# Will this change to a Trainium2 kernel pass its check?

The kernel runs 3 model parts in a row (whispe, codegen350, persimmon) on the 8 cores of one Trainium2 chip. It is written with Tile and Bass and kept as a source tree under src/, which a build step joins into one file. The check builds it, runs it in the instruction-level simulator with the race detector on, and compares the outputs with a reference. The source before the change passes.

## The change

~~~diff
--- a/src/common/ownnorm.py
+++ b/src/common/ownnorm.py
@@ -13,12 +13,13 @@
     @property
     def r(self):
         return slice(*self.rows)
-def dve_stats(k, o):
+def dve_stats(k, o, halves=(0, 1)):
     st = k.t[o.scratch + "_st"]
-    k.dve.wait_ge(k.s["ln_x"], 2 * o.u + 1)
-    k.dve.bn_stats(st[o.r, 0:6], k.bank[o.x[0]][o.r, :])
-    k.dve.wait_ge(k.s["ln_x"], 2 * o.u + 2)
-    k.dve.bn_stats(st[o.r, 6:12], k.bank[o.x[1]][o.r, :]).then_inc(k.s["ln_st"], 1)
+    for i in halves:
+        k.dve.wait_ge(k.s["ln_x"], 2 * o.u + 1 + i)
+        stats = k.dve.bn_stats(st[o.r, 6 * i:6 * i + 6], k.bank[o.x[i]][o.r, :])
+        if i:
+            stats.then_inc(k.s["ln_st"], 1)
 def dve_moments(k, o):
     mv, ve = k.t[o.scratch + "_mv"], k.t[o.scratch + "_ve"]
     k.dve.wait_ge(k.s["ln_st"], o.u + 1)
--- a/src/common/softmax.py
+++ b/src/common/softmax.py
@@ -5,9 +5,10 @@
     return tuple(f"{c.p}_{x}" for x in COUNTS)
 def first_run(c, b):
     return sum(len(r) for r in c.runs[:b])
-def pe_scores(k, c, n):
+def pe_scores(k, c, n, part=slice(None)):
     m, count = c.tiles[n], len(c.pieces[n])
-    for r, (h, k0, k1) in enumerate(c.pieces[n]):
+    for r in range(count)[part]:
+        h, k0, k1 = c.pieces[n][r]
         i = count * n + r
         if i >= len(c.sbanks):
             k.pe.wait_ge(k.s[c.p + "_mx"], i - len(c.sbanks) + 1)
--- a/src/persimmon/up.py
+++ b/src/persimmon/up.py
@@ -2,17 +2,25 @@
 from src.common.types import ACT, ALU
 from src.persimmon.config import HIDDEN
 BANKS = (6, 7, 4, 5)
-SEMS = ("u3_gb", "u3_mm", "u3_rl", "u3_sq")
+ON_ACT = (1, 3, 5, 7)
+SEMS = ("u3_gb", "u3_ga", "u3_mm", "u3_rl", "u3_sq")
 REMOTE = ("r_e6a", "r_e6b")
-def dve_gain(k):
-    vf, g, b = k.t["vf"], COL["persimmon_g_m"], COL["persimmon_b_m"]
-    for c in range(8):
-        if c % 4 == 0:
-            k.dve.wait_ge(k.s["r_e6" + "ab"[c // 4]], 16)
-        src = k.t["nall3"][:, :, c, :].rearrange("p r (m i) -> p m r i", m=2)
-        for n in (c, 8 + c):
-            out = k.t["hT3"][:, n].rearrange("p (m r i) -> p m r i", m=2, r=8)
-            k.dve.tensor_scalar(out, src, vf[:, g + n:g + n + 1], vf[:, b + n:b + n + 1], ALU.mult, ALU.add).then_inc(k.s["u3_gb"], 1)
+def _ends(k, c, s):
+    vf, n = k.t["vf"], 8 * s + c
+    src = k.t["nall3"][:, :, c, :].rearrange("p r (m i) -> p m r i", m=2)
+    out = k.t["hT3"][:, n].rearrange("p (m r i) -> p m r i", m=2, r=8)
+    g, b = COL["persimmon_g_m"] + n, COL["persimmon_b_m"] + n
+    return out, src, vf[:, g:g + 1], vf[:, b:b + 1]
+def gain(k, c):
+    if c % 4 == 0:
+        k.dve.wait_ge(k.s["r_e6" + "ab"[c // 4]], 16)
+    for s in (0,) if c in ON_ACT else (0, 1):
+        out, src, g, b = _ends(k, c, s)
+        k.dve.tensor_scalar(out, src, g, b, ALU.mult, ALU.add).then_inc(k.s["u3_gb"], 1)
+def act_gain(k, c):
+    k.act.wait_ge(k.s["r_e6" + "ab"[c // 4]], 16)
+    out, src, g, b = _ends(k, c, 1)
+    k.act.activation(out, src, ACT.Identity, bias=b, scale=g).then_inc(k.s["u3_ga"], 1)
 def pe(k, tile):
     out = k.bank[BANKS[tile % 4]][:, 0:256]
     if tile == 0:
@@ -25,8 +33,10 @@
         k.pe.wait_ge(k.s["u3_sq"], tile - 3)
     for x in range(16):
         n = 8 * (x % 2) + x // 2
-        if tile == 0:
-            k.pe.wait_ge(k.s["u3_gb"], x + 1)
+        if tile == 0 and x % 2 and x // 2 in ON_ACT:
+            k.pe.wait_ge(k.s["u3_ga"], ON_ACT.index(x // 2) + 1)
+        elif tile == 0:
+            k.pe.wait_ge(k.s["u3_gb"], x + 1 - (x + 1) // 4)
         mm = k.pe.matmul(out, k.t[f"wu3{n // 4}"][:, n % 4, tile::HIDDEN], k.t["hT3"][:, n], start=x == 0, stop=x == 15)
     mm.then_inc(k.s["u3_mm"], 1)
 def act_relu(k, tile):
--- a/src/schedule/first.py
+++ b/src/schedule/first.py
@@ -36,8 +36,8 @@
         n1.pool_rstd(k, m)
     consts.pool_shape(k)
     o1.pool_deal(k, 0)
+    own.pool_rstd(k, o1.NORM[0])
     o1.pool_deal(k, 1)
-    own.pool_rstd(k, o1.NORM[0])
     own.pool_gather_halves(k, o1.NORM[0], "e20", "hall10")
     consts.pool_columns(k)
     own.pool_rstd(k, o1.NORM[1])
@@ -73,10 +73,11 @@
     q1.dve_values(k, 1)
     a1.dve_blocks(k)
     u0, u1 = o1.NORM
+    own.dve_stats(k, u0, (0,))
     a1.dve_norm(k, 4)
+    own.dve_stats(k, u0, (1,))
+    own.dve_moments(k, u0)
     a1.dve_norm(k, 5)
-    own.dve_stats(k, u0)
-    own.dve_moments(k, u0)
     own.dve_scale(k, u0)
     own.dve_lift(k, u0)
     o1.dve_low(k, 0)
@@ -119,8 +120,8 @@
     a1.act_blocks(k)
     u0, u1 = o1.NORM
     a1.act_lift(k, 4)
+    own.act_keep(k, u0)
     a1.act_lift(k, 5)
-    own.act_keep(k, u0)
     own.act_scale(k, u0)
     own.act_lift(k, u0)
     for i in (0, 1):
@@ -167,15 +168,21 @@
     k.pe.wait_ge(k.s["q1_ev"], 8)
     k.pe.wait_ge(k.s["q1_pad"], 5)
     a1.pe_blocks(k)
-    a1.pe_logits(k)
-    o1.pe_open(k, 0)
+    k.pe.wait_ge(k.s["a1_mx"], 24)
+    for a in range(6):
+        a1.pe_logits(k, a)
+        if a in (1, 3):
+            o1.pe_open(k, 0, a // 2)
+        else:
+            warm.pe(k, 1, 2)
+    o1.pe_half(k, 0, 0)
     a1.pe_mix(k, 4)
+    o1.pe_half(k, 0, 1)
     a1.pe_turn(k, 4)
-    o1.pe_half(k, 0, 0)
     a1.pe_mix(k, 5)
+    for i in (0, 1):
+        o1.pe_open(k, 1, i)
     a1.pe_turn(k, 5)
-    o1.pe_half(k, 0, 1)
-    o1.pe_open(k, 1)
     o1.pe_half(k, 1, 0)
     own.pe_turn(k, o1.NORM[0])
     o1.pe_half(k, 1, 1)
@@ -235,14 +242,17 @@
     a2.pe_first_scores(k)
     k.pe.wait_ge(k.s["da"], 6)
     k.pe.wait_ge(k.s["db"], 6)
-    mlp.pe_up(k, m2.FFN, 2)
+    mlp.pe_up(k, m2.FFN, 2, 0)
     a2.pe_rows(k, 0)
-    for a in range(4):
-        a2.pe_logits(k, 0, a)
-        if a in (1, 3):
-            a2.pe_scores(k, 2 + a // 2)
+    a2.pe_scores(k, 2)
+    mlp.pe_up(k, m2.FFN, 2, 1)
+    a2.pe_logits(k, 0, 0)
+    a2.pe_scores(k, 3)
+    a2.pe_logits(k, 0, 1)
+    mlp.pe_up(k, m2.FFN, 3, 0)
+    a2.pe_logits(k, 0, 2)
+    a2.pe_logits(k, 0, 3)
     a2.pe_rows(k, 1)
-    mlp.pe_up(k, m2.FFN, 3, 0)
     a2.pe_mix(k, 0)
     for a in (0, 1):
         a2.pe_logits(k, 1, a)
@@ -252,9 +262,10 @@
     a2.pe_turn(k, 1)
     for n in (2, 3):
         a2.pe_mix(k, n)
+        warm.pe(k, 1, 2)
         a2.pe_turn(k, n)
     k.pe.wait_ge(k.s["w7"], 16)
-    k.pe.wait_ge(k.s["a2_lf"], 4)
+    k.pe.wait_ge(k.s["a2_lf"], 2)
     for q in (6, 7):
         m2.pe_down(k, q)
 def emit(k, loads):
--- a/src/schedule/second.py
+++ b/src/schedule/second.py
@@ -15,40 +15,43 @@
     for j in (1, 0):
         f2.pool_collect(k, j)
 def dve(k):
-    for q in (8, 9):
-        mlp.dve_part(k, q, m2.PIECES[q][1][1])
+    mlp.dve_part(k, 8, m2.PIECES[8][1][1])
     own.dve_stats(k, f2.HAND3)
     own.dve_moments(k, f2.HAND3)
     own.dve_scale(k, f2.HAND3)
+    mlp.dve_part(k, 9, m2.PIECES[9][1][1])
     own.dve_lift(k, f2.HAND3)
     f1.dve_rows(k)
     f2.dve_rows(k)
-    u3.dve_gain(k)
+    for c in range(8):
+        u3.gain(k, c)
     for tile in range(8):
         u3.dve_square(k, tile)
 def act(k):
-    for q in (8, 9):
-        mlp.act_part(k, q, m2.PIECES[q][1][0])
+    mlp.act_part(k, 8, m2.PIECES[8][1][0])
     own.act_keep(k, f2.HAND3)
     own.act_scale(k, f2.HAND3)
+    mlp.act_part(k, 9, m2.PIECES[9][1][0])
     own.act_lift(k, f2.HAND3)
     f1.act_rows(k)
     f2.act_rows(k)
+    for c in u3.ON_ACT:
+        u3.act_gain(k, c)
     for tile in range(8):
         u3.act_relu(k, tile)
 def pe(k):
-    for q in (8, 9):
-        m2.pe_down(k, q)
+    m2.pe_down(k, 8)
     f2.pe_residual(k, 1)
     f2.pe_sum(k, 1)
+    m2.pe_down(k, 9)
+    own.pe_turn(k, f2.HAND3)
     k.pe.wait_ge(k.s["da"], 10)
     k.pe.wait_ge(k.s["db"], 10)
     f1.pe_residual(k, 1)
     f1.pe_sum(k, 1)
-    own.pe_turn(k, f2.HAND3)
     f2.pe_residual(k, 0)
     f2.pe_sum(k, 0)
-    warm.pe(k, 8, 1)
+    warm.pe(k, 4, 1)
     for tile in range(8):
         u3.pe(k, tile)
 def emit(k, loads):
--- a/src/whispe/attention.py
+++ b/src/whispe/attention.py
@@ -10,12 +10,15 @@
     for b in (0, 1):
         sm.pe_scores(k, C, 2 * b + 2)
         sm.pe_rows(k, C, b)
+        if b == 0:
+            warm.pe(k, 1, 5)
+        sm.pe_scores(k, C, 2 * b + 3, slice(0, 2))
         for a in range(6):
             sm.pe_logits(k, C, b, a)
-            if b and a == 1:
-                sm.pe_mix(k, C, 0)
-            if a == 2:
-                sm.pe_scores(k, C, 2 * b + 3)
+            if a == 1:
+                sm.pe_scores(k, C, 2 * b + 3, slice(2, 4))
+                if b:
+                    sm.pe_mix(k, C, 0)
             if b and a == 3:
                 sm.pe_turn(k, C, 0)
                 sm.pe_mix(k, C, 1)
@@ -25,11 +28,8 @@
         if n == 2:
             sm.pe_rows(k, C, 2)
         sm.pe_turn(k, C, n)
-def pe_logits(k):
-    k.pe.wait_ge(k.s["a1_mx"], 24)
-    for a in range(6):
-        sm.pe_logits(k, C, 2, a)
-        warm.pe(k, 1, 2)
+def pe_logits(k, a):
+    sm.pe_logits(k, C, 2, a)
 def pe_mix(k, n):
     sm.pe_mix(k, C, n)
 def pe_turn(k, n):
--- a/src/whispe/outproj.py
+++ b/src/whispe/outproj.py
@@ -13,17 +13,15 @@
 def pool_deal(k, g):
     k.pool.wait_ge(k.s["a1_lf"], 6 if g else 4)
     deal(k, f"e1{g}", k.t[f"mixR1{g}"][:], k.t[f"mixT1{g}"][:])
-def pe_open(k, g):
-    r = slice(*ROWS[g])
-    if g == 0:
+def pe_open(k, g, i):
+    r, out, cols = slice(*ROWS[g]), k.bank[4 * g + i], slice(512 * i, 512 * i + 512)
+    if g == 0 and i == 0:
         k.pe.wait_ge(k.s["xo"], 48)
         k.pe.wait_ge(k.s["c_ld1"], 16 * 6)
-    else:
+    if g == 1 and i == 0:
         k.pe.wait_ge(k.s["a1_ex"], 18)
-    for i in (0, 1):
-        out, cols = k.bank[4 * g + i][r, :], slice(512 * i, 512 * i + 512)
-        k.pe.matmul(out, k.t["ones"][0:1, 0:OWN[g]], k.t["bo"][:, cols], start=True, stop=False)
-        k.pe.matmul(out, k.t["ident"][0:r.stop, r], k.t["xo"][0:r.stop, cols], start=False, stop=False)
+    k.pe.matmul(out[r, :], k.t["ones"][0:1, 0:OWN[g]], k.t["bo"][:, cols], start=True, stop=False)
+    k.pe.matmul(out[r, :], k.t["ident"][0:r.stop, r], k.t["xo"][0:r.stop, cols], start=False, stop=False)
 def pe_half(k, g, i):
     r, cols = slice(*ROWS[g]), slice(512 * i, 512 * i + 512)
     if g == 0 and i == 0:
@@ -34,10 +32,6 @@
     for c in range(8):
         mm = k.pe.matmul(k.bank[4 * g + i][r, :], k.t[f"mixR1{g}"][:, c], k.t[f"wo1{c // 4}"][:, c % 4, cols], start=False, stop=c == 7)
     mm.then_inc(k.s["ln_x"], 1)
-def pe(k, g):
-    pe_open(k, g)
-    pe_half(k, g, 0)
-    pe_half(k, g, 1)
 def dve_low(k, g):
     r = slice(*ROWS[g])
     k.dve.wait_ge(k.s["ln_nc"], g + 1)
~~~

## Review

The diff moves own.dve_stats, dve_moments, dve_scale and act_keep, act_scale between the two mlp parts in src/schedule/second.py, and moves own.pe_turn on PE. The helper file src/common/ownnorm.py is named by the first hunk. Which semaphores do these helpers wait on, and which thresholds do they use?

~~~text
$ cat -n src/common/ownnorm.py | sed -n '1,80p'
1	from typing import NamedTuple
2	from src.common.exchange import gather
3	from src.common.types import ACT, ALU, BF, EPS
4	SEMS = ("ln_x", "ln_st", "ln_ag", "ln_ve", "ln_pw", "ln_hi", "ln_nb", "ln_na", "ln_nc", "ln_tp", "ln_ea", "ln_eb", "ln_lo")
5	class Own(NamedTuple):
6	    u: int
7	    rows: tuple
8	    x: tuple
9	    turned: tuple
10	    keep: str
11	    own: str
12	    scratch: str
13	    @property
14	    def r(self):
15	        return slice(*self.rows)
16	def dve_stats(k, o):
17	    st = k.t[o.scratch + "_st"]
18	    k.dve.wait_ge(k.s["ln_x"], 2 * o.u + 1)
19	    k.dve.bn_stats(st[o.r, 0:6], k.bank[o.x[0]][o.r, :])
20	    k.dve.wait_ge(k.s["ln_x"], 2 * o.u + 2)
21	    k.dve.bn_stats(st[o.r, 6:12], k.bank[o.x[1]][o.r, :]).then_inc(k.s["ln_st"], 1)
22	def dve_moments(k, o):
23	    mv, ve = k.t[o.scratch + "_mv"], k.t[o.scratch + "_ve"]
24	    k.dve.wait_ge(k.s["ln_st"], o.u + 1)
25	    k.dve.bn_aggr(mv[o.r], k.t[o.scratch + "_st"][o.r]).then_inc(k.s["ln_ag"], 1)
26	    k.dve.wait_ge(k.s["ln_ag"], o.u + 1)
27	    k.dve.tensor_scalar_add(ve[o.r, 0:1], mv[o.r, 1:2], EPS).then_inc(k.s["ln_ve"], 1)
28	def pool_rstd(k, o):
29	    k.pool.wait_ge(k.s["ln_ve"], o.u + 1)
30	    rs, ve = k.t[o.scratch + "_rs"], k.t[o.scratch + "_ve"]
31	    k.pool.tensor_tensor(rs[o.r, 0:1], ve[o.r, 0:1], k.t["half"][o.r, 0:1], ALU.pow).then_inc(k.s["ln_pw"], 1)
32	def act_keep(k, o):
33	    k.act.wait_ge(k.s["ln_st"], o.u + 1)
34	    for i in (0, 1):
35	        k.act.copy(k.t[o.keep][o.r, 512 * i:512 * i + 512], k.bank[o.x[i]][o.r, :]).then_inc(k.s["ln_hi"], 1)
36	def dve_scale(k, o):
37	    mv, rs, nb = (k.t[o.scratch + x] for x in ("_mv", "_rs", "_nb"))
38	    k.dve.wait_ge(k.s["ln_pw"], o.u + 1)
39	    k.dve.tensor_scalar(nb[o.r, 0:1], mv[o.r, 0:1], rs[o.r, 0:1], -1.0, ALU.mult, ALU.mult).then_inc(k.s["ln_nb"], 1)
40	    k.dve.wait_ge(k.s["ln_hi"], 2 * o.u + 1)
41	    k.dve.tensor_scalar(k.t[o.scratch + "_n"][o.r, 0:512], k.bank[o.x[0]][o.r, :], mv[o.r, 0:1], rs[o.r, 0:1], ALU.subtract, ALU.mult).then_inc(k.s["ln_na"], 1)
42	def act_scale(k, o):
43	    if o.u:
44	        k.act.wait_ge(k.s["ln_tp"], 2 * o.u)
45	    k.act.wait_ge(k.s["ln_nb"], o.u + 1)
46	    rs, nb = k.t[o.scratch + "_rs"], k.t[o.scratch + "_nb"]
47	    k.act.activation(k.t[o.scratch + "_n"][o.r, 512:1024], k.bank[o.x[1]][o.r, :], ACT.Identity, bias=nb[o.r, 0:1], scale=rs[o.r, 0:1]).then_inc(k.s["ln_nc"], 1)
48	def pe_turn(k, o):
49	    k.pe.wait_ge(k.s["ln_na"], o.u + 1)
50	    k.pe.wait_ge(k.s["ln_nc"], o.u + 1)
51	    n, ng = k.t[o.scratch + "_n"], o.rows[1] - o.rows[0]
52	    for c in range(8):
53	        out = k.bank[o.turned[c // 4]][:].bitcast(BF)[:, ng * (c % 4):ng * (c % 4) + ng]
54	        tp = k.pe.transpose(out, n[o.r, c::8], k.t["ident"][o.r, o.r])
55	        if c % 4 == 3:
56	            tp.then_inc(k.s["ln_tp"], 1)
57	def act_lift(k, o):
58	    ng = o.rows[1] - o.rows[0]
59	    k.act.wait_ge(k.s["ln_tp"], 2 * o.u + 1)
60	    src = k.bank[o.turned[0]][:].bitcast(BF)[:, 0:4 * ng].rearrange("p (c t) -> p c t", c=4)
61	    k.act.copy(k.t[o.own][:, 0:4], src).then_inc(k.s["ln_ea"], 1)
62	def dve_lift(k, o):
63	    ng = o.rows[1] - o.rows[0]
64	    k.dve.wait_ge(k.s["ln_tp"], 2 * o.u + 2)
65	    src = k.bank[o.turned[1]][:].bitcast(BF)[:, 0:4 * ng].rearrange("p (c t) -> p c t", c=4)
66	    k.dve.tensor_copy(k.t[o.own][:, 4:8], src).then_inc(k.s["ln_eb"], 1)
67	def pool_gather(k, o, name, hall):
68	    k.pool.wait_ge(k.s["ln_ea"], o.u + 1)
69	    k.pool.wait_ge(k.s["ln_eb"], o.u + 1)
70	    gather(k, name, k.t[hall][:].rearrange("p r c t -> p r (c t)"), k.t[o.own][:].rearrange("p c t -> p (c t)"))
71	def pool_gather_halves(k, o, name, hall):
72	    n = 4 * (o.rows[1] - o.rows[0])
73	    dst, src = k.t[hall][:].rearrange("p r c t -> p r (c t)"), k.t[o.own][:].rearrange("p c t -> p (c t)")
74	    for half, lifted in enumerate(("ln_ea", "ln_eb")):
75	        k.pool.wait_ge(k.s[lifted], o.u + 1)
76	        gather(k, name + "ab"[half], dst[:, :, n * half:n * half + n], src[:, n * half:n * half + n])
~~~

ownnorm.py lines 16-66 show stats on ln_x 2u+1 and 2u+2, pe_turn on ln_na and ln_nc, dve_scale on ln_pw and ln_hi. The diff reorders these calls in src/schedule/second.py. What does that file import, what does the pool queue hold, and in what order did the calls stand?

~~~text
$ cat -n src/schedule/second.py | sed -n '1,62p'
1	from src.codegen350 import finish as f2
2	from src.codegen350 import mlp as m2
3	from src.common import mlp, stream, warm
4	from src.common import ownnorm as own
5	from src.persimmon import up as u3
6	from src.schedule.common import end
7	from src.whispe import finish as f1
8	def pool(k):
9	    for q in (8, 9):
10	        mlp.pool_part(k, q, f"e5{m2.PIECES[q][0]}", f"land2{m2.PIECES[q][0]}")
11	    own.pool_rstd(k, f2.HAND3)
12	    own.pool_gather_halves(k, f2.HAND3, "e6", "nall3")
13	    k.pool.wait_ge(k.s["r_e6b"], 16)
14	    f1.pool_collect(k, 1)
15	    for j in (1, 0):
16	        f2.pool_collect(k, j)
17	def dve(k):
18	    for q in (8, 9):
19	        mlp.dve_part(k, q, m2.PIECES[q][1][1])
20	    own.dve_stats(k, f2.HAND3)
21	    own.dve_moments(k, f2.HAND3)
22	    own.dve_scale(k, f2.HAND3)
23	    own.dve_lift(k, f2.HAND3)
24	    f1.dve_rows(k)
25	    f2.dve_rows(k)
26	    u3.dve_gain(k)
27	    for tile in range(8):
28	        u3.dve_square(k, tile)
29	def act(k):
30	    for q in (8, 9):
31	        mlp.act_part(k, q, m2.PIECES[q][1][0])
32	    own.act_keep(k, f2.HAND3)
33	    own.act_scale(k, f2.HAND3)
34	    own.act_lift(k, f2.HAND3)
35	    f1.act_rows(k)
36	    f2.act_rows(k)
37	    for tile in range(8):
38	        u3.act_relu(k, tile)
39	def pe(k):
40	    for q in (8, 9):
41	        m2.pe_down(k, q)
42	    f2.pe_residual(k, 1)
43	    f2.pe_sum(k, 1)
44	    k.pe.wait_ge(k.s["da"], 10)
45	    k.pe.wait_ge(k.s["db"], 10)
46	    f1.pe_residual(k, 1)
47	    f1.pe_sum(k, 1)
48	    own.pe_turn(k, f2.HAND3)
49	    f2.pe_residual(k, 0)
50	    f2.pe_sum(k, 0)
51	    warm.pe(k, 8, 1)
52	    for tile in range(8):
53	        u3.pe(k, tile)
54	def emit(k, loads):
55	    stream.issue(k, loads, 15)
56	    pool(k)
57	    act(k)
58	    dve(k)
59	    pe(k)
60	    end(k, "end2")
~~~

second.py lines 8-12 show that pool runs mlp.pool_part for 8 and 9 before own.pool_rstd(HAND3), and the diff leaves pool alone; dve_scale waits on ln_pw, which pool_rstd raises (ownnorm.py lines 28-38). In the changed order dve_scale stands before dve_part(9). Does mlp.pool_part wait for a count that dve_part or act_part raises?

~~~text
$ cat -n src/common/mlp.py | sed -n '1,75p'
1	from typing import NamedTuple
2	from src.common.exchange import deal_rows
3	from src.common.types import ACT, ALU
4	SEMS = ("mg", "up", "ge", "dn", "da", "db")
5	class Ffn(NamedTuple):
6	    u: int
7	    tokens: int
8	    hall: str
9	    arrival: tuple
10	    gain: int
11	    bias: int
12	    wu: str
13	    b_up: int
14	    ubanks: tuple
15	    hid: str
16	    wd: str
17	def dve_gain(k, f):
18	    hall, vf = k.t[f.hall], k.t["vf"]
19	    k.dve.wait_ge(k.s["c_vec"], 3)
20	    for c in range(8):
21	        if c % 4 == 0:
22	            k.dve.wait_ge(k.s["r_" + f.arrival[c // 4]], 16)
23	        part = hall[:, :, c, :]
24	        g, b = vf[:, f.gain + c:f.gain + c + 1], vf[:, f.bias + c:f.bias + c + 1]
25	        k.dve.tensor_scalar(part, part, g, b, ALU.mult, ALU.add).then_inc(k.s["mg"], 1)
26	def pe_up(k, f, tile, half=None):
27	    bank, col = f.ubanks[tile]
28	    out = k.bank[bank][:, col:col + 8 * f.tokens].rearrange("p (r t) -> p r t", r=8)
29	    for c in range(8) if half is None else range(4 * half, 4 * half + 4):
30	        if tile == 0:
31	            k.pe.wait_ge(k.s["mg"], 8 * f.u + c + 1)
32	        mm = k.pe.matmul(out, k.t[f.wu][:, c, tile::4], k.t[f.hall][:, :, c, :], start=c == 0, stop=c == 7)
33	    if half != 0:
34	        mm.then_inc(k.s["up"], 1)
35	def act_gelu(k, f, tile):
36	    bank, col = f.ubanks[tile]
37	    k.act.wait_ge(k.s["c_vec"], 3)
38	    last = max(i for i in range(4) if f.ubanks[i][0] == bank)
39	    k.act.wait_ge(k.s["up"], 4 * f.u + last + 1)
40	    n = f.tokens // 16
41	    src = k.bank[bank][:, col:col + 8 * f.tokens].rearrange("p (r m i) -> p r m i", r=8, m=n)
42	    dst = k.t[f.hid][:, tile].rearrange("p m (r i) -> p r m i", r=8)
43	    k.act.activation(dst, src, ACT.Gelu_apprx_tanh, bias=k.t["vf"][:, f.b_up + tile:f.b_up + tile + 1]).then_inc(k.s["ge"], 1)
44	def pe_down(k, f, m, banks, extra=None, first=False):
45	    hid, wd = k.t[f.hid], k.t[f.wd]
46	    for half in (0, 1):
47	        cols, out = slice(512 * half, 512 * half + 512), k.bank[banks[half]][:]
48	        for i in range(4):
49	            if first and half == 0:
50	                k.pe.wait_ge(k.s["ge"], 4 * f.u + i + 1)
51	            mm = k.pe.matmul(out, hid[:, i, m], wd[:, i, cols], start=i == 0, stop=i == 3 and extra is None)
52	        if extra is not None:
53	            mm = k.pe.matmul(out, extra[0], extra[1][:, cols], start=False, stop=True)
54	        mm.then_inc(k.s["dn"], 1)
55	def act_part(k, q, bank):
56	    k.act.wait_ge(k.s["dn"], 2 * q + 1)
57	    if 4 <= q < 8:
58	        k.act.wait_ge(k.s[f"p{q % 4}"], 16)
59	    k.act.copy(k.t[f"part{q % 4}"][:, 0:512], k.bank[bank][:]).then_inc(k.s["da"], 1)
60	def dve_part(k, q, bank):
61	    k.dve.wait_ge(k.s["dn"], 2 * q + 2)
62	    if 4 <= q < 8:
63	        k.dve.wait_ge(k.s[f"p{q % 4}"], 16)
64	    k.dve.tensor_copy(k.t[f"part{q % 4}"][:, 512:1024], k.bank[bank][:]).then_inc(k.s["db"], 1)
65	def pool_part(k, q, name, land):
66	    k.pool.wait_ge(k.s["da"], q + 1)
67	    k.pool.wait_ge(k.s["db"], q + 1)
68	    deal_rows(k, name, k.t[land][:], k.t[f"part{q % 4}"][:], f"p{q % 4}")
~~~

Yes: mlp.py lines 66-67 make pool_part(9) wait for da and db at 10, and line 64 raises db in dve_part, which the change puts behind dve_scale. second.py lines 9-11 put pool_rstd, which raises ln_pw (ownnorm.py line 31), behind pool_part(9) on pool. Which places in the whole of src/ raise or wait on ln_pw, call pool_rstd, or define HAND3 with its index u?

~~~text
$ grep -rnE 'ln_pw|pool_rstd|HAND3|Own\(|NORM\b|"d[ab]"|ln_ve' src
src/common/mlp.py:4:SEMS = ("mg", "up", "ge", "dn", "da", "db")
src/common/mlp.py:59:    k.act.copy(k.t[f"part{q % 4}"][:, 0:512], k.bank[bank][:]).then_inc(k.s["da"], 1)
src/common/mlp.py:64:    k.dve.tensor_copy(k.t[f"part{q % 4}"][:, 512:1024], k.bank[bank][:]).then_inc(k.s["db"], 1)
src/common/mlp.py:66:    k.pool.wait_ge(k.s["da"], q + 1)
src/common/mlp.py:67:    k.pool.wait_ge(k.s["db"], q + 1)
src/common/ownnorm.py:4:SEMS = ("ln_x", "ln_st", "ln_ag", "ln_ve", "ln_pw", "ln_hi", "ln_nb", "ln_na", "ln_nc", "ln_tp", "ln_ea", "ln_eb", "ln_lo")
src/common/ownnorm.py:5:class Own(NamedTuple):
src/common/ownnorm.py:27:    k.dve.tensor_scalar_add(ve[o.r, 0:1], mv[o.r, 1:2], EPS).then_inc(k.s["ln_ve"], 1)
src/common/ownnorm.py:28:def pool_rstd(k, o):
src/common/ownnorm.py:29:    k.pool.wait_ge(k.s["ln_ve"], o.u + 1)
src/common/ownnorm.py:31:    k.pool.tensor_tensor(rs[o.r, 0:1], ve[o.r, 0:1], k.t["half"][o.r, 0:1], ALU.pow).then_inc(k.s["ln_pw"], 1)
src/common/ownnorm.py:38:    k.dve.wait_ge(k.s["ln_pw"], o.u + 1)
src/whispe/norm_in.py:16:def pool_rstd(k, m):
src/whispe/plan.py:44:        "ln_ve": Place(_b + 31 * KB + 96, (96, 8), F32, "out1", "hand2"),
src/whispe/outproj.py:8:NORM = tuple(Own(g, ROWS[g], (4 * g, 4 * g + 1), (4 * g + 2, 4 * g + 3), "x1h", f"own1{g}", "ln") for g in (0, 1))
src/persimmon/down.py:10:        k.pe.wait_ge(k.s["da"], q - 1)
src/persimmon/down.py:11:        k.pe.wait_ge(k.s["db"], q - 1)
src/schedule/common.py:21:HAND2 = ownnorm.Own(2, (0, 64), f1.BANKS[0], (4, 5), "y0", "own2", "ln")
src/schedule/first.py:36:        n1.pool_rstd(k, m)
src/schedule/first.py:40:    own.pool_rstd(k, o1.NORM[0])
src/schedule/first.py:41:    own.pool_gather_halves(k, o1.NORM[0], "e20", "hall10")
src/schedule/first.py:43:    own.pool_rstd(k, o1.NORM[1])
src/schedule/first.py:45:    own.pool_gather(k, o1.NORM[1], "e21", "hall11")
src/schedule/first.py:48:    own.pool_rstd(k, HAND2)
src/schedule/first.py:75:    u0, u1 = o1.NORM
src/schedule/first.py:120:    u0, u1 = o1.NORM
src/schedule/first.py:180:    own.pe_turn(k, o1.NORM[0])
src/schedule/first.py:197:    own.pe_turn(k, o1.NORM[1])
src/schedule/first.py:206:            k.pe.wait_ge(k.s["da"], q - 1)
src/schedule/first.py:207:            k.pe.wait_ge(k.s["db"], q - 1)
src/schedule/first.py:215:    k.pe.wait_ge(k.s["da"], 4)
src/schedule/first.py:216:    k.pe.wait_ge(k.s["db"], 4)
src/schedule/first.py:221:    k.pe.wait_ge(k.s["da"], 5)
src/schedule/first.py:222:    k.pe.wait_ge(k.s["db"], 5)
src/schedule/first.py:236:    k.pe.wait_ge(k.s["da"], 6)
src/schedule/first.py:237:    k.pe.wait_ge(k.s["db"], 6)
src/schedule/second.py:11:    own.pool_rstd(k, f2.HAND3)
src/schedule/second.py:12:    own.pool_gather_halves(k, f2.HAND3, "e6", "nall3")
src/schedule/second.py:20:    own.dve_stats(k, f2.HAND3)
src/schedule/second.py:21:    own.dve_moments(k, f2.HAND3)
(51 lines in all)
~~~

The printed part of the list gives ln_pw one raise (ownnorm.py line 31) and one wait (line 38), with pool_rstd for NORM[0], NORM[1], HAND2 (u=2) and HAND3; 11 of 51 lines stayed unseen, HAND3's definition among them. second.py line 1 imports it from src/codegen350/finish. What is its u, which banks does it use, and who raises ln_x for it?

~~~text
$ cat -n src/codegen350/finish.py | sed -n '1,60p'
1	from src.common.exchange import collect
2	from src.common.ownnorm import Own
3	SEMS = ("y1_x", "y1_a", "y1_b")
4	REMOTE = ("r_y10", "r_y11")
5	HAND3 = Own(3, (0, 32), (0, 1), (2, 3), "y11", "own3", "lm")
6	BANKS = ((4, 5), (0, 1))
7	def pe_residual(k, j):
8	    for i in (0, 1):
9	        out, cols = k.bank[BANKS[j][i]][0:32, :], slice(512 * i, 512 * i + 512)
10	        k.pe.matmul(out, k.t["ones"][0:1, 0:32], k.t["bd2"][:, cols], start=True, stop=False)
11	        k.pe.matmul(out, k.t["ident"][0:64, 32 * j:32 * j + 32], k.t["y0"][0:64, cols], start=False, stop=False)
12	def pe_sum(k, j):
13	    for u in (0, 1):
14	        k.pe.wait_ge(k.s[f"r_e5{2 * j + u}"], 16)
15	        for i in (0, 1):
16	            sel = k.t["sel"][:, 80 - 16 * u:112 - 16 * u]
17	            mm = k.pe.matmul(k.bank[BANKS[j][i]][0:32, :], sel, k.t[f"land2{2 * j + u}"][:, 512 * i:512 * i + 512], start=False, stop=u == 1)
18	            if u:
19	                mm.then_inc(k.s["ln_x" if j else "y1_x"], 1)
20	def act_rows(k):
21	    k.act.wait_ge(k.s["y1_x"], 1)
22	    k.act.copy(k.t["y10"][:, 0:512], k.bank[BANKS[0][0]][0:32, :]).then_inc(k.s["y1_a"], 1)
23	def dve_rows(k):
24	    k.dve.wait_ge(k.s["y1_x"], 2)
25	    k.dve.tensor_copy(k.t["y10"][:, 512:1024], k.bank[BANKS[0][1]][0:32, :]).then_inc(k.s["y1_b"], 1)
26	def pool_collect(k, j):
27	    if j:
28	        k.pool.wait_ge(k.s["ln_hi"], 8)
29	    else:
30	        k.pool.wait_ge(k.s["y1_a"], 1)
31	        k.pool.wait_ge(k.s["y1_b"], 1)
32	    collect(k, f"y1{j}", k.d[f"y1{j}"][:, :], k.t[f"y1{j}"][:])
33	def store(k, j):
34	    k.sp.dma_start(k.outs[1][256 * j:256 * j + 256, :], k.d[f"y1{j}"][:, :])
~~~

The earlier list was cut off at 40 of 51 lines, and the wait in dve_scale (ownnorm.py line 38) could be met early if another instruction raised ln_pw. Which lines of src/ name ln_pw, and which clear or reset semaphores?

~~~text
$ grep -rnE '"ln_(pw|ve|st|x)"|dve_scale|dve_moments|clear|reset|HAND3 ?=' src
src/common/ownnorm.py:4:SEMS = ("ln_x", "ln_st", "ln_ag", "ln_ve", "ln_pw", "ln_hi", "ln_nb", "ln_na", "ln_nc", "ln_tp", "ln_ea", "ln_eb", "ln_lo")
src/common/ownnorm.py:18:    k.dve.wait_ge(k.s["ln_x"], 2 * o.u + 1)
src/common/ownnorm.py:20:    k.dve.wait_ge(k.s["ln_x"], 2 * o.u + 2)
src/common/ownnorm.py:21:    k.dve.bn_stats(st[o.r, 6:12], k.bank[o.x[1]][o.r, :]).then_inc(k.s["ln_st"], 1)
src/common/ownnorm.py:22:def dve_moments(k, o):
src/common/ownnorm.py:24:    k.dve.wait_ge(k.s["ln_st"], o.u + 1)
src/common/ownnorm.py:27:    k.dve.tensor_scalar_add(ve[o.r, 0:1], mv[o.r, 1:2], EPS).then_inc(k.s["ln_ve"], 1)
src/common/ownnorm.py:29:    k.pool.wait_ge(k.s["ln_ve"], o.u + 1)
src/common/ownnorm.py:31:    k.pool.tensor_tensor(rs[o.r, 0:1], ve[o.r, 0:1], k.t["half"][o.r, 0:1], ALU.pow).then_inc(k.s["ln_pw"], 1)
src/common/ownnorm.py:33:    k.act.wait_ge(k.s["ln_st"], o.u + 1)
src/common/ownnorm.py:36:def dve_scale(k, o):
src/common/ownnorm.py:38:    k.dve.wait_ge(k.s["ln_pw"], o.u + 1)
src/whispe/norm_in.py:9:def dve_moments(k, m):
src/whispe/norm_in.py:27:def dve_scale(k, m):
src/whispe/plan.py:42:        "ln_st": Place(_b + 31 * KB, (96, 12), F32, "out1", "hand2"),
src/whispe/plan.py:44:        "ln_ve": Place(_b + 31 * KB + 96, (96, 8), F32, "out1", "hand2"),
src/whispe/outproj.py:36:    mm.then_inc(k.s["ln_x"], 1)
src/whispe/finish.py:21:                mm.then_inc(k.s["y0_x" if g else "ln_x"], 1)
src/persimmon/config.py:8:    (_UP[3:4], "mlp1", "mlp3", (("ln_x", 4), ("q2_mm", 3))),
src/persimmon/config.py:9:    (_DOWN[0:1], "mlp1", "mlp3", (("ln_x", 4), ("q2_mm", 3))),
src/schedule/first.py:58:    n1.dve_moments(k, 0)
src/schedule/first.py:59:    n1.dve_moments(k, 1)
src/schedule/first.py:60:    n1.dve_scale(k, 0)
src/schedule/first.py:61:    n1.dve_moments(k, 2)
src/schedule/first.py:63:    n1.dve_moments(k, 3)
src/schedule/first.py:66:    n1.dve_moments(k, 4)
src/schedule/first.py:68:    n1.dve_moments(k, 5)
src/schedule/first.py:69:    n1.dve_scale(k, 5)
src/schedule/first.py:79:    own.dve_moments(k, u0)
src/schedule/first.py:80:    own.dve_scale(k, u0)
src/schedule/first.py:84:    own.dve_moments(k, u1)
src/schedule/first.py:86:    own.dve_scale(k, u1)
src/schedule/first.py:95:    own.dve_moments(k, HAND2)
src/schedule/first.py:96:    own.dve_scale(k, HAND2)
src/schedule/second.py:21:    own.dve_moments(k, f2.HAND3)
src/schedule/second.py:22:    own.dve_scale(k, f2.HAND3)
src/codegen350/finish.py:5:HAND3 = Own(3, (0, 32), (0, 1), (2, 3), "y11", "own3", "lm")
src/codegen350/finish.py:19:                mm.then_inc(k.s["ln_x" if j else "y1_x"], 1)
~~~

finish.py line 5 gives HAND3 u=3 with banks (0, 1), so dve_scale needs ln_pw at 4, and the grep shows that ln_pw is raised in ownnorm.py line 31 alone in src/. No clear or reset matched. Second.py imports src/codegen350/mlp as m2; which banks do PIECES 8 and 9 have, and what does pe_down wait for?

~~~text
$ cat -n src/codegen350/mlp.py | sed -n '1,60p'
1	from src.common import mlp
2	from src.common.mlp import Ffn
3	from src.common.plan import COL
4	REMOTE = tuple(f"r_e5{m}" for m in range(4))
5	FFN = Ffn(2, 64, "hall2", ("e4a", "e4b"), COL["codegen350_g_a"], COL["codegen350_b_a"], "wu2", COL["codegen350_b_up"],
6	          ((4, 0), (5, 0), (6, 0), (7, 0)), "hid2", "wd2")
7	PIECES = {6: (2, (4, 5)), 7: (3, (6, 7)), 8: (0, (4, 5)), 9: (1, (6, 7))}
8	def pe_down(k, q):
9	    m, banks = PIECES[q]
10	    if q >= 8:
11	        k.pe.wait_ge(k.s["da"], q - 1)
12	        k.pe.wait_ge(k.s["db"], q - 1)
13	    mlp.pe_down(k, FFN, m, banks, extra=(k.t["mixT2"][:, m], k.t["wo2"]), first=q == 6)
~~~

The ln_pw chain of NORM[0] also changed in src/schedule/first.py, where the first hunk moves own.pool_rstd ahead of pool_deal(1), and the next two move dve_stats and dve_moments ahead of a1.dve_norm(5) and act_keep ahead of a1.act_lift(5). In what order do the pool and dve queues stand in lines 28-100?

~~~text
$ cat -n src/schedule/first.py | sed -n '28,100p'
28	    consts.sp_late(k)
29	    for n in range(5, 15):
30	        stream.issue(k, loads, n)
31	def pool(k):
32	    consts.pool_ident(k)
33	    consts.pool_fill(k)
34	    exchange.hello(k)
35	    for m in range(6):
36	        n1.pool_rstd(k, m)
37	    consts.pool_shape(k)
38	    o1.pool_deal(k, 0)
39	    o1.pool_deal(k, 1)
40	    own.pool_rstd(k, o1.NORM[0])
41	    own.pool_gather_halves(k, o1.NORM[0], "e20", "hall10")
42	    consts.pool_columns(k)
43	    own.pool_rstd(k, o1.NORM[1])
44	    k.pool.wait_ge(k.s["r_e20b"], 16)
45	    own.pool_gather(k, o1.NORM[1], "e21", "hall11")
46	    for q in range(4):
47	        mlp.pool_part(k, q, f"e3{q}", f"land1{q}")
48	    own.pool_rstd(k, HAND2)
49	    own.pool_gather_halves(k, HAND2, "e4", "hall2")
50	    k.pool.wait_ge(k.s["r_e4b"], 16)
51	    for q in (4, 5):
52	        mlp.pool_part(k, q, f"e3{q}", f"land1{q}")
53	    f1.pool_collect(k, 0)
54	    for q in (6, 7):
55	        mlp.pool_part(k, q, f"e5{m2.PIECES[q][0]}", f"land2{m2.PIECES[q][0]}")
56	def dve(k):
57	    q1.dve_pads(k)
58	    n1.dve_moments(k, 0)
59	    n1.dve_moments(k, 1)
60	    n1.dve_scale(k, 0)
61	    n1.dve_moments(k, 2)
62	    consts.dve_columns(k)
63	    n1.dve_moments(k, 3)
64	    n1.lift(k, 1)
65	    fold.dve(k)
66	    n1.dve_moments(k, 4)
67	    n1.lift(k, 3)
68	    n1.dve_moments(k, 5)
69	    n1.dve_scale(k, 5)
70	    n1.lift(k, 5)
71	    q1.dve_values(k, 0)
72	    consts.dve_sel(k)
73	    q1.dve_values(k, 1)
74	    a1.dve_blocks(k)
75	    u0, u1 = o1.NORM
76	    a1.dve_norm(k, 4)
77	    a1.dve_norm(k, 5)
78	    own.dve_stats(k, u0)
79	    own.dve_moments(k, u0)
80	    own.dve_scale(k, u0)
81	    own.dve_lift(k, u0)
82	    o1.dve_low(k, 0)
83	    own.dve_stats(k, u1)
84	    own.dve_moments(k, u1)
85	    mlp.dve_gain(k, m1.FFN[0])
86	    own.dve_scale(k, u1)
87	    own.dve_lift(k, u1)
88	    o1.dve_low(k, 1)
89	    for q in range(4):
90	        mlp.dve_part(k, q, m1.BANKS[q][1])
91	        if q == 1:
92	            mlp.dve_gain(k, m1.FFN[1])
93	    q2.dve_pads(k)
94	    own.dve_stats(k, HAND2)
95	    own.dve_moments(k, HAND2)
96	    own.dve_scale(k, HAND2)
97	    own.dve_lift(k, HAND2)
98	    mlp.dve_part(k, 4, m1.BANKS[4][1])
99	    mlp.dve_gain(k, m2.FFN)
100	    mlp.dve_part(k, 5, m1.BANKS[5][1])
~~~

The PE hunks of src/schedule/first.py move a1.pe_logits, o1.pe_open and o1.pe_half around a1.pe_mix and a1.pe_turn, and o1.NORM[0] uses banks 0 to 3 by outproj.py line 8. In what order did PE run these steps before, and which waits stand between them?

~~~text
$ cat -n src/schedule/first.py | sed -n '116,195p'
116	    n1.lift(k, 4)
117	    q1.act_evacuate(k, 0)
118	    q1.act_evacuate(k, 1)
119	    a1.act_blocks(k)
120	    u0, u1 = o1.NORM
121	    a1.act_lift(k, 4)
122	    a1.act_lift(k, 5)
123	    own.act_keep(k, u0)
124	    own.act_scale(k, u0)
125	    own.act_lift(k, u0)
126	    for i in (0, 1):
127	        tb.act_turned(k, i)
128	    own.act_keep(k, u1)
129	    tb.act_tables(k)
130	    own.act_scale(k, u1)
131	    own.act_lift(k, u1)
132	    for tile in range(4):
133	        mlp.act_gelu(k, m1.FFN[0], tile)
134	    for q in range(4):
135	        mlp.act_part(k, q, m1.BANKS[q][0])
136	    for tile in (0, 1):
137	        mlp.act_gelu(k, m1.FFN[1], tile)
138	    own.act_keep(k, HAND2)
139	    own.act_scale(k, HAND2)
140	    own.act_lift(k, HAND2)
141	    for tile in (2, 3):
142	        mlp.act_gelu(k, m1.FFN[1], tile)
143	    for q in (4, 5):
144	        mlp.act_part(k, q, m1.BANKS[q][0])
145	    q2.act_values(k)
146	    for n in (0, 1):
147	        q2.act_turned(k, n)
148	    sm.act_preload(k)
149	    a2.act(k)
150	    for tile in range(4):
151	        mlp.act_gelu(k, m2.FFN, tile)
152	    for q in (6, 7):
153	        mlp.act_part(k, q, m2.PIECES[q][1][0])
154	def pe(k):
155	    k.pe.wait_ge(k.s["c_pool"], 12)
156	    n1.pe_turn(k, 0)
157	    consts.pe_columns(k)
158	    for m in (1, 2, 3):
159	        n1.pe_turn(k, m)
160	    fold.pe(k)
161	    q1.pe(k, 0)
162	    n1.pe_turn(k, 4)
163	    n1.pe_turn(k, 5)
164	    q1.pe_values(k, 0)
165	    q1.pe(k, 1)
166	    q1.pe_values(k, 1)
167	    k.pe.wait_ge(k.s["q1_ev"], 8)
168	    k.pe.wait_ge(k.s["q1_pad"], 5)
169	    a1.pe_blocks(k)
170	    a1.pe_logits(k)
171	    o1.pe_open(k, 0)
172	    a1.pe_mix(k, 4)
173	    a1.pe_turn(k, 4)
174	    o1.pe_half(k, 0, 0)
175	    a1.pe_mix(k, 5)
176	    a1.pe_turn(k, 5)
177	    o1.pe_half(k, 0, 1)
178	    o1.pe_open(k, 1)
179	    o1.pe_half(k, 1, 0)
180	    own.pe_turn(k, o1.NORM[0])
181	    o1.pe_half(k, 1, 1)
182	    k.pe.wait_ge(k.s["ln_ea"], 1)
183	    k.pe.wait_ge(k.s["ln_eb"], 1)
184	    tb.pe_turn(k)
185	    warm.pe(k, 8, 3)
186	    tb.pe_spread(k)
187	    k.pe.wait_ge(k.s["ln_lo"], 2)
188	    warm.pe(k, 8, 0)
189	    big, small = m1.FFN
190	    k.pe.wait_ge(k.s["w3"], 16)
191	    for tile in range(4):
192	        if tile == 2:
193	            k.pe.wait_ge(k.s["tb_out"], 2)
194	        mlp.pe_up(k, big, tile, 0)
195	    k.pe.wait_ge(k.s["a1_mn"], 6)
~~~

src/common/softmax.py is named by the diff, which splits pe_scores into parts and interleaves them with pe_logits in src/whispe/attention.py. Which banks do scores and logits write, and which semaphores guard each reuse?

~~~text
$ cat -n src/common/softmax.py | sed -n '1,80p'
1	from src.common.types import ACT, ALU, AX, BF
2	COUNTS = ("sc", "mx", "nm", "rw", "re", "lg", "ex", "av", "rc", "mn", "tr", "lf")
3	SCALE = 0.125
4	def sems(c):
5	    return tuple(f"{c.p}_{x}" for x in COUNTS)
6	def first_run(c, b):
7	    return sum(len(r) for r in c.runs[:b])
8	def pe_scores(k, c, n):
9	    m, count = c.tiles[n], len(c.pieces[n])
10	    for r, (h, k0, k1) in enumerate(c.pieces[n]):
11	        i = count * n + r
12	        if i >= len(c.sbanks):
13	            k.pe.wait_ge(k.s[c.p + "_mx"], i - len(c.sbanks) + 1)
14	        rows, bank = slice(64 * h, 64 * h + 64), k.bank[c.sbanks[i % len(c.sbanks)]]
15	        q, keys = k.t[f"q{c.layer}{h}"], k.t[f"k{c.layer}{h}"]
16	        mm = k.pe.matmul(bank[:, 0:k1 - k0], q[rows, 128 * m:128 * m + 128], keys[rows, k0:k1], start=True, stop=not c.causal)
17	        if c.causal:
18	            mm = k.pe.matmul(bank[:, k1 - k0 - 128:k1 - k0], k.t["ident"][:], k.t["mask"][:], start=False, stop=True)
19	        mm.then_inc(k.s[c.p + "_sc"], 1)
20	def dve_max(k, c, n):
21	    count, nm = len(c.pieces[n]), k.t[c.p + "_nm"]
22	    for r, (h, k0, k1) in enumerate(c.pieces[n]):
23	        i = count * n + r
24	        k.dve.wait_ge(k.s[c.p + "_sc"], i + 1)
25	        src = k.bank[c.sbanks[i % len(c.sbanks)]][:, 0:k1 - k0]
26	        if c.parts == 1:
27	            k.dve.tensor_reduce(nm[:, n, h:h + 1], src, AX.X, ALU.max, negate=True).then_inc(k.s[c.p + "_mx"], 1)
28	        else:
29	            mx = k.t[c.p + "_mx"]
30	            k.dve.tensor_reduce(mx[:, n, h, r // 2:r // 2 + 1], src, AX.X, ALU.max).then_inc(k.s[c.p + "_mx"], 1)
31	    if c.parts == 2:
32	        k.dve.wait_ge(k.s[c.p + "_mx"], count * (n + 1))
33	        k.dve.tensor_reduce(nm[:, n], k.t[c.p + "_mx"][:, n], AX.X, ALU.max, negate=True).then_inc(k.s[c.p + "_nm"], 1)
34	def pe_rows(k, c, b):
35	    r0 = first_run(c, b)
36	    bank, nm = k.bank[c.lbanks[r0 % 2]], k.t[c.p + "_nm"]
37	    if c.parts == 1:
38	        k.pe.wait_ge(k.s[c.p + "_mx"], len(c.pieces[0]) * (2 * b + 2))
39	    else:
40	        k.pe.wait_ge(k.s[c.p + "_nm"], 2 * b + 2)
41	    if r0 >= 2:
42	        k.pe.wait_ge(k.s[c.p + "_ex"], r0 - 1)
43	    for u in (0, 1):
44	        for h in (0, 1):
45	            pad = 64 - 64 * h
46	            mm = k.pe.matmul(bank[pad:pad + 1, 128 * u:128 * u + 128], nm[:, 2 * b + u, h:h + 1], k.t["ident"][:], start=True, stop=True)
47	    mm.then_inc(k.s[c.p + "_rw"], 1)
48	def act_rows(k, c, b):
49	    bank, j = k.bank[c.lbanks[first_run(c, b) % 2]], c.blocks[b]
50	    k.act.wait_ge(k.s[c.p + "_rw"], b + 1)
51	    for h in (0, 1):
52	        pad = slice(64 - 64 * h, 65 - 64 * h)
53	        k.act.copy(k.t[f"q{c.layer}{h}"][pad, 256 * j:256 * j + 256], bank[pad, 0:256]).then_inc(k.s[c.p + "_re"], 1)
54	def pe_logits(k, c, b, a):
55	    r, j = first_run(c, b) + a, c.blocks[b]
56	    h, tiles = c.runs[b][a]
57	    bank, q, keys = k.bank[c.lbanks[r % 2]], k.t[f"q{c.layer}{h}"], k.t[f"k{c.layer}{h}"]
58	    if a == 0:
59	        k.pe.wait_ge(k.s[c.p + "_re"], 2 * b + 2)
60	    elif r >= 2:
61	        k.pe.wait_ge(k.s[c.p + "_ex"], r - 1)
62	    at = 0
63	    for kt, _, q0, w, masked in tiles:
64	        q1 = 256 * j + q0
65	        mm = k.pe.matmul(bank[:, at:at + w], keys[:, 128 * kt:128 * kt + 128], q[:, q1:q1 + w], start=True, stop=not masked)
66	        if masked:
67	            mm = k.pe.matmul(bank[:, at:at + 128], k.t["ident"][:], k.t["maskT"][:], start=False, stop=True)
68	        at += w
69	    mm.then_inc(k.s[c.p + "_lg"], 1)
70	def act_exp(k, c, b, a):
71	    r = first_run(c, b) + a
72	    h, tiles = c.runs[b][a]
73	    width, col = sum(t[3] for t in tiles), tiles[0][1]
74	    if b >= 2 and a == 0:
75	        k.act.wait_ge(k.s[c.p + "_av"], 2 * b - 2)
76	    k.act.wait_ge(k.s[c.p + "_lg"], r + 1)
77	    k.act.activation(k.t[f"pT{c.layer}{b % 2}"][:, h, col:col + width], k.bank[c.lbanks[r % 2]][:, 0:width], ACT.Exp, scale=SCALE).then_inc(k.s[c.p + "_ex"], 1)
78	def pe_mix(k, c, n):
79	    b = n // 2
80	    pT, v, bank = k.t[f"pT{c.layer}{b % 2}"], k.t[f"v{c.layer}"], k.bank[c.mbank]
~~~

src/whispe/attention.py is changed in pe_blocks and pe_logits, and softmax.py holds the helper with the per-step guards. In which order do the score, logit and mix steps stand there before the change?

~~~text
$ cat -n src/whispe/attention.py | sed -n '1,60p'
1	from src.common import softmax as sm
2	from src.common import warm
3	from src.whispe.config import Attn as C
4	SEMS = sm.sems(C)
5	def pe_blocks(k):
6	    sm.pe_scores(k, C, 0)
7	    warm.pe(k, 3, 5)
8	    sm.pe_scores(k, C, 1)
9	    warm.pe(k, 3, 5)
10	    for b in (0, 1):
11	        sm.pe_scores(k, C, 2 * b + 2)
12	        sm.pe_rows(k, C, b)
13	        for a in range(6):
14	            sm.pe_logits(k, C, b, a)
15	            if b and a == 1:
16	                sm.pe_mix(k, C, 0)
17	            if a == 2:
18	                sm.pe_scores(k, C, 2 * b + 3)
19	            if b and a == 3:
20	                sm.pe_turn(k, C, 0)
21	                sm.pe_mix(k, C, 1)
22	    sm.pe_turn(k, C, 1)
23	    for n in (2, 3):
24	        sm.pe_mix(k, C, n)
25	        if n == 2:
26	            sm.pe_rows(k, C, 2)
27	        sm.pe_turn(k, C, n)
28	def pe_logits(k):
29	    k.pe.wait_ge(k.s["a1_mx"], 24)
30	    for a in range(6):
31	        sm.pe_logits(k, C, 2, a)
32	        warm.pe(k, 1, 2)
33	def pe_mix(k, n):
34	    sm.pe_mix(k, C, n)
35	def pe_turn(k, n):
36	    sm.pe_turn(k, C, n)
37	def dve_blocks(k):
38	    for n in (0, 1, 2, 3):
39	        sm.dve_max(k, C, n)
40	    for n in (0, 1):
41	        sm.dve_max(k, C, n + 4)
42	        sm.dve_norm(k, C, n)
43	    for n in (2, 3):
44	        sm.dve_norm(k, C, n)
45	def dve_norm(k, n):
46	    sm.dve_norm(k, C, n)
47	def act_blocks(k):
48	    for b in (0, 1):
49	        sm.act_rows(k, C, b)
50	        for a in range(6):
51	            sm.act_exp(k, C, b, a)
52	            if b and a == 3:
53	                sm.lift(k, C, 0)
54	    sm.lift(k, C, 1)
55	    sm.lift(k, C, 2)
56	    sm.act_rows(k, C, 2)
57	    sm.lift(k, C, 3)
58	    for a in range(6):
59	        sm.act_exp(k, C, 2, a)
60	def act_lift(k, n):
~~~

softmax.py lines 11-13 make score step i wait for a1_mx at i minus the count of sbanks plus 1, and attention.py lines 40-42 place dve_norm(0) between dve_max(4) and dve_max(5), while the change puts all of pe_scores(5) before pe_mix(0). attention.py line 3 takes C from src/whispe/config. How many sbanks does Attn have, and do sbanks, lbanks or mbank meet banks 0 and 1 of o1.pe_open?

~~~text
$ cat -n src/whispe/config.py | sed -n '1,60p'
1	T, BLOCKS = 768, 3
2	TILES = 6
3	GROUPS = ((0, 4), (4, 6))
4	ON_DVE = (0, 5)
5	LIFT_DVE = (1, 3, 5)
6	OWN = (64, 32)
7	ROWS = ((0, 64), (64, 96))
8	_ALL = slice(None)
9	_QKV = tuple(("wqkv1", (_ALL, i), f"whispe_w_{n}", "(p k) n -> p k n", dict(p=128), (), (128, 3, 8, 128)) for i, n in enumerate("qkv"))
10	_WO = tuple((f"wo1{h}", _ALL, "whispe_w_o", "(r p) n -> p r n", dict(p=128), (_ALL, slice(4 * h, 4 * h + 4)), (128, 4, 1024)) for h in (0, 1))
11	LOADS = (
12	    (_QKV, "start", "qkv1"),
13	    (_WO[:1], "start", "out1"),
14	    (_WO[1:], "start", "out1"),
15	    ((("wu1", _ALL, "whispe_w_up", "(p k) n -> p k n", dict(p=128), (), (128, 8, 512)),), "start", "hand2"),
16	    ((("wd1", _ALL, "whispe_w_down", "(p f) n -> p f n", dict(p=128), (), (128, 4, 1024)),), "start", "hand2"),
17	)
18	class Attn:
19	    p, layer, causal = "a1", "1", False
20	    tiles = (0, 1, 2, 3, 4, 5)
21	    blocks = (0, 1, 2)
22	    parts = 2
23	    lift_on_dve = False
24	    sbanks, lbanks, mbank, tbank = (0, 1, 2, 3), (4, 5), 6, 7
25	    pieces = (((0, 0, 512), (1, 0, 512), (0, 512, 768), (1, 512, 768)),) * 6
26	    runs = tuple((h, tuple((kt, 256 * kt, 0, 256, False) for kt in (2 * a, 2 * a + 1))) for h in (0, 1) for a in (0, 1, 2))
27	    runs = (runs,) * 3
28	    keys = ((0, 1, 2, 3, 4, 5),) * 6
29	    @staticmethod
30	    def column(n, kt):
31	        return 256 * kt + 128 * (n % 2)
32	    @staticmethod
33	    def lifted(k, n):
34	        j, u = n // 2, n % 2
35	        g, at = (0, 32 * j) if j < 2 else (1, 0)
36	        return k.t[f"mixT1{g}"][:, 4 * u:4 * u + 4, at:at + 32], "p (c i) -> p c i", dict(c=4)
~~~

whispe/config.py line 24 has four sbanks (0 to 3), lbanks 4 and 5, mbank 6: score step 23 needs a1_mx at 20, reached by dve_max(4) before dve_norm(0), so that order closes. The changed second.py crosses dve_scale, dve_part(9) and pool_part(9) against pool's order. The a2 hunks, with a2_lf lowered from 4 to 2, were not opened and stay open. Does the check report a deadlock?

## Verdict

1. The change puts HAND3's dve_scale ahead of dve_part(9), and act_scale ahead of act_part(9), in second.py; pool's list is unchanged.
2. Before: both parts (lines 18-19, 30-31) came first, so da and db reached 10, pool passed pool_part(9) (lines 9-10) and ran pool_rstd (line 11).
3. Now: DVE stops in dve_scale on ln_pw at u+1 = 4 (ownnorm.py line 38; u=3, codegen350/finish.py line 5). The grep shows ln_pw raised only at ownnorm.py line 31, by pool_rstd. Pool reaches it after pool_part(9), which needs da and db at 10 (mlp.py lines 66-67). The tenth db comes from dve_part(9) (line 64), behind dve_scale. ACT closes a second loop: act_scale waits on ln_nb at 4 (line 45), raised after ln_pw (line 39), ahead of act_part(9).
4. Scores: step 23 needs a1_mx at 20 (softmax.py lines 11-13, four sbanks); dve_max(4) supplies it before dve_norm(0). Closed.
5. pe_open(0) writes banks 0 and 1, which are sbanks; the a1_mx wait at 24 stays ahead. pe_open(1) keeps a1_ex at 18 for banks 4 and 5. Closed.
6. Open: the a2 order and a2_lf lowered from 4 to 2, the gain split, and pool_deal(1) behind pool_rstd; a race there is possible.
7. The crossed order in step 3 weighs most: a deadlock, assuming each engine keeps its issue order.

Forecast: deadlock.

## The check

~~~text
tile_stack_whispe_codegen350_persimmon.py: 39 modules, 1716 lines
E   concourse.bass_interp.DeadlockException: Deadlock detected!
Core 0 deadlocked waiting for Sem143 (da), sem=9 is_ge 10 in I-1892
Core 0 deadlocked waiting for Sem130 (ln_pw), sem=3 is_ge 4 in I-1966
Core 0 deadlocked waiting for Sem132 (ln_nb), sem=3 is_ge 4 in I-1916
Core 0 deadlocked waiting for Sem133 (ln_na), sem=3 is_ge 4 in I-2042
Core 0 deadlocked waiting for Sem210 (u3_gb), sem=0 is_ge 1 in I-1886
(cores stuck: [0, 1, 2, 3, 4, 5, 6, 7]; every core's waits and its program are in check.log)
1 failed
~~~

## Finding the cause

The output names da at 9 of 10, ln_pw, ln_nb and ln_na at 3 of 4, which matches pool standing in pool_part(9) ahead of pool_rstd(HAND3). Moving pool_rstd between the parts should cure it. Where are the HAND3 tiles lm_* and own3, and land2, placed?

~~~text
$ grep -rnE '"lm|lm_|y11|own3|nall3|land2|"part|hT3|"half"' src
src/main.py:34:        for name, rows in (("y00", 512), ("y01", 256), ("y10", 256), ("y11", 256)):
src/bringup/base.py:17:    k.half = c.tile([128, 8], F32, name="half")
src/bringup/l2.py:94:    land = k.big.tile([128, 4, 1024], BF, name="land2")
src/bringup/l2.py:96:        part = k.small.tile([128, 1024], BF, name="part")
src/bringup/l1.py:81:        part = k.small.tile([128, 1024], BF, name="part")
src/bringup/l3.py:15:    own = k.big.tile([128, 8, 32], BF, name="own3")
src/bringup/l3.py:43:        part = k.small.tile([128, 2048], BF, name="part3")
src/bringup/l3.py:59:    land2 = k.big.tile([128, 8, 512], BF, name="land2y")
src/bringup/l3.py:60:    gather(k, y2[:], land2[:], dict(repeat="R p f -> S p R f"))
src/bringup/l3.py:63:        nc.sync.dma_start(v[n], land2[32 * n:32 * n + 32])
src/common/mlp.py:59:    k.act.copy(k.t[f"part{q % 4}"][:, 0:512], k.bank[bank][:]).then_inc(k.s["da"], 1)
src/common/mlp.py:64:    k.dve.tensor_copy(k.t[f"part{q % 4}"][:, 512:1024], k.bank[bank][:]).then_inc(k.s["db"], 1)
src/common/mlp.py:68:    deal_rows(k, name, k.t[land][:], k.t[f"part{q % 4}"][:], f"p{q % 4}")
src/common/consts.py:47:    for name, value in (("half", -0.5), ("ones", 1.0), ("sel", 0.0), ("seltmp", 1.0), ("mask", 0.0), ("maskT", 0.0), ("spread", 1.0)):
src/common/plan.py:10:    "half": Place(_C + 1152, (128, 8), F32),
src/common/plan.py:31:} | {f"part{i}": Place(RING + 2 * KB * i, (128, 1024), BF, "mlp1", "end") for i in range(4)}
src/common/softmax.py:110:    k.act.activation(k.t["act0"][0:1, 0:1], k.t["half"][0:1, 0:1], ACT.Exp)
src/common/ownnorm.py:32:    k.pool.tensor_tensor(rs[o.r, 0:1], ve[o.r, 0:1], k.t["half"][o.r, 0:1], ALU.pow).then_inc(k.s["ln_pw"], 1)
src/whispe/norm_in.py:23:    k.pool.tensor_tensor(rs[:, m:m + 1], ve[:, m:m + 1], k.t["half"][:, 0:1], ALU.pow).then_inc(k.s["n1_pw"], 1)
src/persimmon/plan.py:4:    "own3": Place(B, (128, 8, 32), BF, "hand3", "mlp3"),
src/persimmon/plan.py:5:    "nall3": Place(B + KB, (128, 8, 8, 32), BF, "hand3", "mlp3"),
src/persimmon/plan.py:6:    "hT3": Place(A + 9 * KB, (128, 16, 256), BF, "hand3", "mlp3"),
src/persimmon/up.py:10:    src = k.t["nall3"][:, :, c, :].rearrange("p r (m i) -> p m r i", m=2)
src/persimmon/up.py:11:    out = k.t["hT3"][:, n].rearrange("p (m r i) -> p m r i", m=2, r=8)
src/persimmon/up.py:40:        mm = k.pe.matmul(out, k.t[f"wu3{n // 4}"][:, n % 4, tile::HIDDEN], k.t["hT3"][:, n], start=x == 0, stop=x == 15)
src/persimmon/finish.py:10:        k.pe.matmul(out, k.t["ident"][0:32, 0:32], k.t["y11"][:, 512 * half:512 * half + 512], start=False, stop=False)
src/schedule/ends.py:3:    "hid2 wd2 wo2 mixT2 part0 part1 land20 land21 land22 land23 sel ones ident bd2 y0 y10 y11 half vf x1h x1l land14 land15 bd1 own3 nall3 hT3 hid3 "
src/schedule/ends.py:4:    "lm_st lm_mv lm_ve lm_rs lm_nb lm_n wu30 wu31 wu32 wu33 rl0 rl1 wd33"
src/schedule/ends.py:6:THIRD = "hid3 wd30 wd31 wd32 wd33 part0 part1 part2 part3 land30 land31 land32 land33 ones bd3 ident y11 sel y20 y21 got20 got21"
src/schedule/ends.py:13:    return {(k.s[f"p{i}"], v): [k.t[f"part{i}"][:]] for i, v in values.items()}
src/schedule/ends.py:16:    done = {(k.s["end1"], 4): _all(k, places, "start", "mlp2", but=("land20", "land21", "wd33", "y10", "y11", "hT3")) + [k.d["y00"][:, :]]}
src/schedule/ends.py:26:    done = {(k.s["end2"], 4): _listed(k, SECOND, range(8)) + [k.d[n][:, :] for n in ("y01", "y10", "y11")]}
src/schedule/ends.py:29:    done |= {(k.s["sent"], 16 * 5): [t["y0"][:], t["y10"][:], t["y11"][:]]}
src/schedule/ends.py:31:    done |= {(k.s["r_y10"], 16): [k.d["y10"][:, :]], (k.s["r_y11"], 16): [k.d["y11"][:, :]]}
src/schedule/first.py:55:        mlp.pool_part(k, q, f"e5{m2.PIECES[q][0]}", f"land2{m2.PIECES[q][0]}")
src/schedule/second.py:10:        mlp.pool_part(k, q, f"e5{m2.PIECES[q][0]}", f"land2{m2.PIECES[q][0]}")
src/schedule/second.py:12:    own.pool_gather_halves(k, f2.HAND3, "e6", "nall3")
src/codegen350/plan.py:6:    | {f"land2{m}": Place(A + 32 * KB + 2 * KB * m, (128, 1024), BF, "mlp2", "hand3") for m in range(4)}
src/codegen350/plan.py:12:    "lm_st": Place(A + 44 * KB + 128, (32, 12), F32, "hand3", "hand3"),
src/codegen350/plan.py:13:    "lm_mv": Place(A + 44 * KB + 192, (32, 2), F32, "hand3", "hand3"),
(47 lines in all)
~~~

The reordered src/schedule/first.py is now in place, and its PE part lowers the a2_lf wait from 4 to 2 ahead of m2.pe_down. Which steps stand ahead of that wait on PE?

~~~text
$ cat -n src/schedule/first.py | sed -n '225,275p'
225	    own.pe_turn(k, HAND2)
226	    k.pe.wait_ge(k.s["ge"], 8)
227	    mlp.pe_down(k, small, 0, m1.BANKS[4])
228	    k.pe.wait_ge(k.s["da"], 5)
229	    k.pe.wait_ge(k.s["db"], 5)
230	    mlp.pe_down(k, small, 1, m1.BANKS[5])
231	    k.pe.wait_ge(k.s["w5"], 64)
232	    for half in (0, 1):
233	        q2.pe(k, half)
234	    k.pe.wait_ge(k.s["w6"], 16)
235	    k.pe.wait_ge(k.s["ln_ea"], 3)
236	    k.pe.wait_ge(k.s["ln_eb"], 3)
237	    for half in (0, 1):
238	        mlp.pe_up(k, m2.FFN, 0, half)
239	        q2.pe_rotate(k, half)
240	    q2.pe_values(k)
241	    mlp.pe_up(k, m2.FFN, 1)
242	    a2.pe_first_scores(k)
243	    k.pe.wait_ge(k.s["da"], 6)
244	    k.pe.wait_ge(k.s["db"], 6)
245	    mlp.pe_up(k, m2.FFN, 2, 0)
246	    a2.pe_rows(k, 0)
247	    a2.pe_scores(k, 2)
248	    mlp.pe_up(k, m2.FFN, 2, 1)
249	    a2.pe_logits(k, 0, 0)
250	    a2.pe_scores(k, 3)
251	    a2.pe_logits(k, 0, 1)
252	    mlp.pe_up(k, m2.FFN, 3, 0)
253	    a2.pe_logits(k, 0, 2)
254	    a2.pe_logits(k, 0, 3)
255	    a2.pe_rows(k, 1)
256	    a2.pe_mix(k, 0)
257	    for a in (0, 1):
258	        a2.pe_logits(k, 1, a)
259	    a2.pe_turn(k, 0)
260	    a2.pe_mix(k, 1)
261	    mlp.pe_up(k, m2.FFN, 3, 1)
262	    a2.pe_turn(k, 1)
263	    for n in (2, 3):
264	        a2.pe_mix(k, n)
265	        warm.pe(k, 1, 2)
266	        a2.pe_turn(k, n)
267	    k.pe.wait_ge(k.s["w7"], 16)
268	    k.pe.wait_ge(k.s["a2_lf"], 2)
269	    for q in (6, 7):
270	        m2.pe_down(k, q)
271	def emit(k, loads):
272	    sp(k, loads)
273	    pool(k)
274	    act(k)
275	    dve(k)
~~~

In src/common/softmax.py the lift helper below line 78 decides what a2_lf counts. Which engine raises lf, and which banks do the mix and turn steps use?

~~~text
$ cat -n src/common/softmax.py | sed -n '79,130p'
79	def pe_mix(k, c, n):
80	    b = n // 2
81	    pT, v, bank = k.t[f"pT{c.layer}{b % 2}"], k.t[f"v{c.layer}"], k.bank[c.mbank]
82	    k.pe.wait_ge(k.s[c.p + "_ex"], first_run(c, b + 1))
83	    if n:
84	        k.pe.wait_ge(k.s[c.p + "_mn"], n)
85	    for h in (0, 1):
86	        for kt in c.keys[n]:
87	            p = c.column(n, kt)
88	            mm = k.pe.matmul(bank[:, 128 * h:128 * h + 65], pT[:, h, p:p + 128], v[:, kt, h, 0:65], start=kt == 0, stop=kt == c.keys[n][-1])
89	    mm.then_inc(k.s[c.p + "_av"], 1)
90	def dve_norm(k, c, n):
91	    bank, rc = k.bank[c.mbank][:, 0:256].rearrange("p (h e) -> p h e", h=2), k.t[c.p + "_rc"]
92	    k.dve.wait_ge(k.s[c.p + "_av"], n + 1)
93	    k.dve.reciprocal(rc[:, n], bank[:, :, 64]).then_inc(k.s[c.p + "_rc"], 1)
94	    if n >= 2:
95	        k.dve.wait_ge(k.s[c.p + "_tr"], n - 1)
96	    k.dve.wait_ge(k.s[c.p + "_rc"], n + 1)
97	    out = k.t[f"mix{c.layer}"][:, n % 2].rearrange("p (h e) -> p h e", h=2)
98	    k.dve.tensor_tensor(out, bank[:, :, 0:64], rc[:, n].unsqueeze(2).broadcast_to([128, 2, 64]), ALU.mult).then_inc(k.s[c.p + "_mn"], 1)
99	def pe_turn(k, c, n):
100	    k.pe.wait_ge(k.s[c.p + "_mn"], n + 1)
101	    if n:
102	        k.pe.wait_ge(k.s[c.p + "_lf"], n)
103	    k.pe.transpose(k.bank[c.tbank][:].bitcast(BF)[:, 0:128], k.t[f"mix{c.layer}"][:, n % 2], k.t["ident"][:]).then_inc(k.s[c.p + "_tr"], 1)
104	def lift(k, c, n):
105	    engine, copy = (k.dve, k.dve.tensor_copy) if c.lift_on_dve else (k.act, k.act.copy)
106	    engine.wait_ge(k.s[c.p + "_tr"], n + 1)
107	    out, pattern, sizes = c.lifted(k, n)
108	    copy(out, k.bank[c.tbank][:].bitcast(BF)[:, 0:128].rearrange(pattern, **sizes)).then_inc(k.s[c.p + "_lf"], 1)
109	def act_preload(k):
110	    k.act.activation(k.t["act0"][0:1, 0:1], k.t["half"][0:1, 0:1], ACT.Exp)
~~~

softmax.py lines 99-108 show lf raised by each lift of a transposed tile from tbank; first.py line 268 now waits for a2_lf at 2 before pe_down(6). codegen350/plan.py line 12 places lm_st from tag hand3. Which bytes do the lm_ tiles and y11 share with others there?

~~~text
$ cat -n src/codegen350/plan.py | sed -n '1,45p'
1	from src.common.arena import A, Place
2	from src.common.types import BF, F32, KB
3	_TILES = (
4	    {f"{n}2{h}": Place(A + 13 * KB + KB * i, (128, 512), BF, "hand2", "attn2") for i, (n, h) in enumerate((n, h) for n in "qk" for h in (0, 1))}
5	    | {n: Place(A + 9 * KB + KB * i, (128, 512), BF, "qkv2", "qkv2") for i, n in enumerate(("qC", "qS", "kC", "kS"))}
6	    | {f"land2{m}": Place(A + 32 * KB + 2 * KB * m, (128, 1024), BF, "mlp2", "hand3") for m in range(4)}
7	    | {f"y1{j}": Place(A + 40 * KB + 2 * KB * j, (32, 1024), BF, "hand3", "end") for j in (0, 1)}
8	)
9	_SMALL = {
10	    "a2_nm": Place(A + 50 * KB, (128, 4, 2), BF, "attn2", "attn2"),
11	    "a2_rc": Place(A + 50 * KB + 32, (128, 4, 2), F32, "attn2", "attn2"),
12	    "lm_st": Place(A + 44 * KB + 128, (32, 12), F32, "hand3", "hand3"),
13	    "lm_mv": Place(A + 44 * KB + 192, (32, 2), F32, "hand3", "hand3"),
14	    "lm_ve": Place(A + 44 * KB + 224, (32, 8), F32, "hand3", "hand3"),
15	    "lm_rs": Place(A + 44 * KB + 256, (32, 8), F32, "hand3", "hand3"),
16	    "lm_nb": Place(A + 44 * KB + 288, (32, 8), F32, "hand3", "hand3"),
17	    "lm_n": Place(A + 46 * KB, (32, 1024), BF, "hand3", "hand3"),
18	}
19	PLACES = _TILES | _SMALL | {
20	    "own2": Place(A, (128, 8, 64), BF, "hand2", "qkv2"),
21	    "hall2": Place(A + KB, (128, 8, 8, 64), BF, "hand2", "mlp2"),
22	    "vT": Place(A + 17 * KB, (128, 512), BF, "qkv2", "qkv2"),
23	    "v2": Place(A + 18 * KB, (128, 4, 2, 66), BF, "hand2", "attn2"),
24	    "pT20": Place(A + 20 * KB, (128, 2, 896), BF, "attn2", "attn2"),
25	    "pT21": Place(A + 24 * KB, (128, 2, 384), BF, "attn2", "attn2"),
26	    "mix2": Place(A + 26 * KB, (128, 2, 128), BF, "attn2", "attn2"),
27	    "mixT2": Place(A + 27 * KB, (128, 4, 128), BF, "attn2", "mlp2"),
28	    "hid2": Place(A + 28 * KB, (128, 4, 4, 128), BF, "mlp2", "mlp2"),
29	}
~~~

pe_down(8) and f2.pe_sum(1) now run before pe_down(9) on PE, and act_keep writes y11 between act_part(8) and act_part(9) on ACT. Which banks and tile order does the attention configuration of codegen350 have, and does lift run on dve or act?

~~~text
$ cat -n src/codegen350/config.py | sed -n '1,50p'
1	T, OWN = 512, 64
2	_ALL = slice(None)
3	_QKVO = tuple((f"w{n}2", _ALL, f"codegen350_w_{n}", "(p k) n -> p k n", dict(p=128), (), (128, 8, 128)) for n in "qkv")
4	_QKVO += (("wo2", _ALL, "codegen350_w_o", "p n -> p n", {}, (), (128, 1024)),)
5	LOADS = (
6	    (_QKVO, "start", "mlp2"),
7	    ((("wu2", _ALL, "codegen350_w_up", "(p k) n -> p k n", dict(p=128), (), (128, 8, 512)),), "start", "mlp2"),
8	    ((("wd2", _ALL, "codegen350_w_down", "(p f) n -> p f n", dict(p=128), (), (128, 4, 1024)),), "start", "mlp2"),
9	)
10	class Attn:
11	    p, layer, causal = "a2", "2", True
12	    tiles, blocks, parts = (2, 3, 0, 1), (1, 0), 1
13	    lift_on_dve = True
14	    sbanks, lbanks, mbank, tbank = (0, 1), (2, 3), 0, 1
15	    pieces = tuple(((0, 0, 128 * m + 128), (1, 0, 128 * m + 128)) for m in tiles)
16	    runs = (
17	        tuple((h, run) for h in (0, 1) for run in (
18	            ((0, 0, 0, 256, False), (1, 256, 0, 256, False)),
19	            ((2, 512, 0, 256, True), (3, 768, 128, 128, True)),
20	        )),
21	        tuple((h, ((0, 0, 0, 256, True), (1, 256, 128, 128, True))) for h in (0, 1)),
22	    )
23	    keys = ((0, 1, 2), (0, 1, 2, 3), (0,), (0, 1))
24	    @staticmethod
25	    def column(n, kt):
26	        last = 3 if n < 2 else 1
27	        return 256 * kt + (0 if kt == last else 128 * (n % 2))
28	    @staticmethod
29	    def lifted(k, n):
30	        j, c0 = Attn.tiles[n] // 2, 4 * (Attn.tiles[n] % 2)
31	        out = k.t["mixT2"][:, 2 * j:2 * j + 2, 16 * c0:16 * c0 + 64].rearrange("p u (c i) -> p c u i", c=4)
32	        return out, "p (c u i) -> p c u i", dict(c=4, u=2)
~~~

src/schedule/first.py lists the dve queue up to line 100 as printed earlier, with the a2 part behind it unseen. Which dve steps stand between a2 and the parts 6 and 7, so that the db count covers the lifts of a2?

~~~text
$ cat -n src/schedule/first.py | sed -n '98,112p'
98	    own.dve_lift(k, HAND2)
99	    mlp.dve_part(k, 4, m1.BANKS[4][1])
100	    mlp.dve_gain(k, m2.FFN)
101	    mlp.dve_part(k, 5, m1.BANKS[5][1])
102	    for n in (0, 1):
103	        q2.dve_products(k, n)
104	    q2.dve_values(k)
105	    a2.dve(k)
106	    for q in (6, 7):
107	        mlp.dve_part(k, q, m2.PIECES[q][1][1])
108	def act(k):
109	    consts.act_early(k)
110	    n1.act_scale(k, 1)
111	    n1.lift(k, 0)
112	    n1.act_scale(k, 2)
~~~

PE now runs own.pe_turn(HAND3) ahead of f1.pe_residual and f1.pe_sum, and u3 follows. src/whispe/finish.py holds f1's banks and semaphores. Do its banks meet banks 2 and 3 that HAND3's transposes write?

~~~text
$ cat -n src/whispe/finish.py | sed -n '1,50p'
1	from src.common.exchange import collect
2	from src.whispe.config import OWN, ROWS
3	SEMS = ("y0_x", "y0_a", "y0_b")
4	REMOTE = ("r_y00", "r_y01")
5	BANKS = ((2, 3), (6, 7))
6	def pe_residual(k, g):
7	    r = slice(*ROWS[g])
8	    for i in (0, 1):
9	        out, cols = k.bank[BANKS[g][i]][r, :], slice(512 * i, 512 * i + 512)
10	        k.pe.matmul(out, k.t["ones"][0:1, 0:OWN[g]], k.t["bd1"][:, cols], start=True, stop=False)
11	        for x in ("x1h", "x1l"):
12	            k.pe.matmul(out, k.t["ident"][0:r.stop, r], k.t[x][0:r.stop, cols], start=False, stop=False)
13	def pe_sum(k, g):
14	    r, n, first = slice(*ROWS[g]), OWN[g] // 16, 4 * g
15	    for m in range(n):
16	        k.pe.wait_ge(k.s[f"r_e3{first + m}"], 16)
17	        for i in (0, 1):
18	            sel = k.t["sel"][:, 80 - 16 * m:80 - 16 * m + OWN[g]]
19	            mm = k.pe.matmul(k.bank[BANKS[g][i]][r, :], sel, k.t[f"land1{first + m}"][:, 512 * i:512 * i + 512], start=False, stop=m == n - 1)
20	            if m == n - 1:
21	                mm.then_inc(k.s["y0_x" if g else "ln_x"], 1)
22	def act_rows(k):
23	    r = slice(*ROWS[1])
24	    k.act.wait_ge(k.s["y0_x"], 1)
25	    k.act.copy(k.t["y0"][r, 0:512], k.bank[BANKS[1][0]][r, :]).then_inc(k.s["y0_a"], 1)
26	def dve_rows(k):
27	    r = slice(*ROWS[1])
28	    k.dve.wait_ge(k.s["y0_x"], 2)
29	    k.dve.tensor_copy(k.t["y0"][r, 512:1024], k.bank[BANKS[1][1]][r, :]).then_inc(k.s["y0_b"], 1)
30	def pool_collect(k, g):
31	    if g == 0:
32	        k.pool.wait_ge(k.s["ln_hi"], 6)
33	    else:
34	        k.pool.wait_ge(k.s["y0_a"], 1)
35	        k.pool.wait_ge(k.s["y0_b"], 1)
36	    collect(k, f"y0{g}", k.d[f"y0{g}"][:, :], k.t["y0"][slice(*ROWS[g]), :])
37	def store(k, g):
38	    j0, n = 2 * g, 2 - g
39	    out = k.outs[0].rearrange("(j c i) d -> j c i d", j=3, c=8)
40	    src = k.d[f"y0{g}"][:, :].rearrange("(c j i) d -> j c i d", c=8, j=n)
41	    for j in range(n):
42	        k.sp.dma_start(out[j0 + j], src[j])
~~~

finish.py line 5 puts f1's group 1 in banks 6 and 7, clear of HAND3's transposes in 2 and 3. dve runs a2.dve before parts 6 and 7 (first.py lines 105-107), so pe_down(8), which waits for db at 7, follows the a2 lifts. codegen350/plan.py places lm_ and y11 from A+42 KB on, off hid2 and land2. Does pool_rstd between the two parts let the run finish?

The output names da at 9 of 10 and ln_pw, ln_nb and ln_na each at 3 of 4. Pool (second.py lines 9-11) stands in pool_part(9), which waits for da and db at 10 (mlp.py lines 66-67), and holds pool_rstd(HAND3) behind it. DVE stands in dve_scale at ln_pw 4 (ownnorm.py line 38), raised only by pool_rstd (line 31), with dve_part(9) behind it. ACT stands in act_scale at ln_nb 4 (line 45), raised by dve_scale (line 39), with act_part(9) behind it. PE waits for ln_na at 4 in own.pe_turn. The change moved dve_part(9) and act_part(9) behind the scale steps in dve and act but left pool's order unchanged.

~~~diff
--- a/src/schedule/second.py
+++ b/src/schedule/second.py
@@ -6,9 +6,9 @@
 from src.schedule.common import end
 from src.whispe import finish as f1
 def pool(k):
-    for q in (8, 9):
-        mlp.pool_part(k, q, f"e5{m2.PIECES[q][0]}", f"land2{m2.PIECES[q][0]}")
+    mlp.pool_part(k, 8, f"e5{m2.PIECES[8][0]}", f"land2{m2.PIECES[8][0]}")
     own.pool_rstd(k, f2.HAND3)
+    mlp.pool_part(k, 9, f"e5{m2.PIECES[9][0]}", f"land2{m2.PIECES[9][0]}")
     own.pool_gather_halves(k, f2.HAND3, "e6", "nall3")
     k.pool.wait_ge(k.s["r_e6b"], 16)
     f1.pool_collect(k, 1)
~~~

The check likely passes. pool_rstd(HAND3) needs ln_ve at 4, which rests on f2.pe_sum(1) and the arrivals of pieces 2 and 3, sent by pool_part(6) and pool_part(7). It then raises ln_pw to 4, and dve_scale, act_scale, both parts 9 and pool_part(9) follow.

~~~text
tile_stack_whispe_codegen350_persimmon.py: 39 modules, 1716 lines
Relative error of output 0 in the simulator: 3.503e-03
Relative error of output 1 in the simulator: 4.930e-03
Relative error of output 2 in the simulator: 5.715e-03
1 passed
~~~

The fix was run again with one part left out at a time (lines of the changed kernel):
- src/schedule/second.py:9: needed; without it: E   concourse.bass_interp.DeadlockException: Deadlock detected!
- src/schedule/second.py:12: needed; without it: E   concourse.bass_interp.DeadlockException: Deadlock detected!

## Why

In src/schedule/second.py the change moved dve_part(9) behind dve_scale and act_part(9) behind act_scale, but left pool with pool_part(9) ahead of pool_rstd(HAND3). pool_part(9) waits for da and db at 10, dve_scale for ln_pw at 4, which pool_rstd raises, and act_scale for ln_nb at 4, which dve_scale raises. The run stopped in a deadlock with da at 9 and ln_pw, ln_nb and ln_na at 3. With pool_rstd between pool_part(8) and pool_part(9) the check passed. The runs do not separate the DVE loop from the ACT loop.

In these runs a deadlock came where pool kept part 9 ahead of pool_rstd while DVE and ACT had their scale steps ahead of part 9; the check passed with pool_rstd between pool_part(8) and pool_part(9).

Read before the verdict: src/common/ownnorm.py:1-80, src/schedule/second.py:1-62, src/common/mlp.py:1-75, src/codegen350/finish.py:1-60, src/codegen350/mlp.py:1-60, src/schedule/first.py:28-100, src/schedule/first.py:116-195, src/common/softmax.py:1-80, src/whispe/attention.py:1-60, src/whispe/config.py:1-60.
